# Will this change to a Trainium2 kernel pass its check?

The kernel runs 3 model parts in a row (falcon, hunyuan, whisper) on the 8 cores of one Trainium2 chip. It is written with Tile and Bass and kept as a source tree under src/, which a build step joins into one file. The check builds it, runs it in the instruction-level simulator with the race detector on, and compares the outputs with a reference. The source before the change passes.

## The change

~~~diff
--- a/src/common/layout.py
+++ b/src/common/layout.py
@@ -49,17 +49,21 @@
     mean=(3,), var=(4,), gps=(6, 7, 6), bps=(5,), xps=(6, 7),
     up=(0, 1, 2, 3, 4, 5), dn=(0, 1, 2, 3, 4, 0, 1, 2, 3, 4, 0, 1, 2, 3, 4, 0, 1, 0),
 )
-WHISPER = dict(memT=R1, w_up=R0, w_down=R2, w_coO=R0 + 22528, w_coC=R0 + 25088)
+WHISPER = dict(
+    mem0=R3 + 9856, mem1=R3 + 12416, **{f"mem{f}": R2 + 2560 * (f - 2) for f in range(2, 6)},
+    **{f"turned{f}": R2 + 10240 + 2560 * f for f in range(6)},
+    w_up=R0, w_down=R2, w_coO=R0 + 22528, w_coC=R0 + 25088,
+)
 WHISPER_EARLY = [(E1, R2), (E2, E3), (R4 + 9280, R4 + 17856)]
-WHISPER_BESIDE = [(R3, E2), (R1 + 15360, R1 + 16896), (R5, R5 + 11072), (R4 + 17856, R0), (R0 + 31744, R5),
-                  (R1 + 25344, R3), (R0 + 16896, R0 + 22528)]
+WHISPER_BESIDE = [(R3, E2), (R1, R1 + 16896), (R5, R5 + 11072), (R4 + 17856, R0), (R0 + 31744, R5), (R1 + 25344, R3),
+                  (R0 + 16896, R0 + 22528)]
 WHISPER_BEHIND = [(R1 + 16896, R1 + 25344), (R0 + 26368, R0 + 31744), (R0 + 12800, R0 + 16896), (R4, R4 + 9280),
                   (R2 + 12800, R2 + 16896), (R2 + 19712, R1)]
 WHISPER_KEPT = WHISPER_BESIDE + WHISPER_BEHIND
 WHISPER_BANKS = dict(
     lnA=(5,), hT=(7, 5), b_qkv=(2,), xres=(3,), qk=(6,), v=(7,),
     qkT=(5,), qkcT=(7,), s=(6, 5, 7), sPT=(6,), smix=(5,),
-    memT=(0, 1), kv=(2, 3, 4), kv_late=(6, 7),
+    kv=(2, 3, 4), kv_late=(6, 7),
     x=(5, 6), gram=(7,),
     cqrows=(0,), cqgb=(5,), cq=(7,), cqT=(7,), cqcT=(5,),
     cs=(0, 3), PT=(0, 3, 1, 4), norm=(0,), co=(2,), coc=(5,),
@@ -80,6 +84,9 @@
     _apart("hunyuan's first weights beside falcon's down phase", down + FALCON_KEPT + first)
     x = [(FALCON["outbuf"], FALCON["outbuf"] + 24 * KB)]
     x.append((FALCON["outbuf"] + 24 * KB, FALCON["outbuf"] + 32 * KB))
+    turned = _of(WHISPER, mem0=2560, mem1=2560, mem2=10240, turned0=15360)
+    _apart("whisper's frames beside hunyuan's self-attention", x[1:] + turned + _of(
+        HUNYUAN, zn=4096, wmod2=5632, z=4224, w_o=30976, w_cq=30976, wckv=5632, qT=24640) + EARLY + HUNYUAN_KEPT)
     norm = _of(HUNYUAN, hT=16896, zn=4096, z=4224, wmod2=5632, w_o=30976, wckv=5632, qT=8288)
     first = [span for span in first if span[1] <= R2 + 29920]
     first = [span for span in first if span[0] >= R2 + 16896 or span[1] <= R2]
@@ -88,9 +95,8 @@
               recv=33792, cAll=16896, rall=3072, x2tok=2112)
     _apart("whisper's first weights beside hunyuan's ffn", ffn + HUNYUAN_KEPT + WHISPER_EARLY)
     down = _of(HUNYUAN, part=8448, w_down=16896, hid=9216, t4=5632, o=2112, recv=33792, x2tok=2112)
-    down += _of(WHISPER, memT=15360)
     _apart("whisper's first stages beside hunyuan's down projection", down + HUNYUAN_KEPT + WHISPER_EARLY + WHISPER_BESIDE)
-    late = _of(WHISPER, memT=15360, w_up=12800, w_down=12800, w_coO=2560, w_coC=1280)
+    late = _of(WHISPER, w_up=12800, w_down=12800, w_coO=2560, w_coC=1280)
     outg = (HUNYUAN["outg"], HUNYUAN["outg"] + 2816)
     _apart("whisper's x beside its own tiles", late + WHISPER_KEPT + WHISPER_EARLY + [outg])
 
--- a/src/common/planner.py
+++ b/src/common/planner.py
@@ -115,20 +115,18 @@
     for word in words.split():
         jobs[word[0]](*map(int, word[1:]))
 class Background:
-    def __init__(self, stream, units, clash, mark):
-        self.stream, self.units, self.clash, self.mark = stream, units, clash, mark
-        self.evacuate, self.pending = None, ""
+    def __init__(self, stream, units, mark):
+        self.stream, self.units, self.mark, self.evacuate = stream, units, mark, None
         self.loads = []
     def run(self, names, load=True):
         for name in names.split():
-            assert not self.clash(self.pending, name), (self.pending, name)
             after = self.units.pop(name)()
             self.settle()
-            self.evacuate, self.pending = after, name
+            self.evacuate = after
             if self.loads and load:
                 self.stream.behind([self.loads.pop(0)], self.mark())
     def settle(self):
         if self.evacuate:
             self.evacuate()
-        self.evacuate, self.pending = None, ""
+        self.evacuate = None
 
--- a/src/hunyuan/ahead.py
+++ b/src/hunyuan/ahead.py
@@ -17,7 +17,7 @@
     k.start()
     k.m01 = k.keep("mall22", [128, 8, 22])
     return [k.m01]
-def plan_ahead(k, f, loaded):
+def plan_ahead(k, f, loaded, turned_frames):
     op, send = f.plan.op, f.plan.send
     f.plan.add_banks("tp", len(k.memory.banks["tp"]))
     alloc_stats(k)
@@ -54,9 +54,11 @@
             first = op(f"{tag}.{n}", {pe: (us, emit)}, deps, 52.5 + 0.1 * t0, opens="tp", scope="h_" + tag)
             done = op(f"{tag}.{n}.out", {engine: (us_out, out)}, [first], 4, closes=[first], scope="h_" + tag)
             turned[t0 // 2].append(done)
-    plan_qkv(k, f, op, turned, bias)
+    projected = plan_qkv(k, f, op, turned, bias)
     settled = f.settle("settle_parts", "all", f.copied[3, 3], 9.0, 8.5)
-    plan_text_kv(k, op, plan_loads(k, f, turned[NT // 2 - 1], settled), settled)
+    text, last = plan_loads(k, f, turned[NT // 2 - 1], settled)
+    plan_text_kv(k, op, text, settled)
+    turned_frames.plan(f, lambda: k.bank("tp", [128, 5, 128], BF, name="memT"), last, projected)
 def plan_text_kv(k, op, loaded, settled):
     at = lambda name, engine, us, emit, deps, prio, **kw: op(
         f"h_text.{name}", {engine: (us, emit)}, deps, prio, scope="h_text", **kw)
@@ -96,7 +98,7 @@
         ("w_cq", 4.0, w_cq, [*turned, f.down_pe[3, 0]]),
     ):
         last = ops[name] = f.load("h_" + name, size, emit, [last, *free], prio=61)
-    return ops["text"]
+    return ops["text"], ops["own_rows"]
 def plan_qkv(k, f, op, turned, bias):
     def alloc():
         alloc_norm(k)
@@ -133,4 +135,5 @@
             b = op(f"h_{tag}", {"pe": (0.27, scores)}, [out[t] for t in (i, 3)], 58, opens="tp", scope="h_" + tag)
             most = lambda u=u, i=i, s=s: max_of(k, k.units[u], i, 0, keys, s)
             op(f"h_{tag}.dve", {"dve": (0.62, most)}, [b], 6, closes=[b], scope="h_" + tag)
+    return a
 
--- a/src/hunyuan/plan.py
+++ b/src/hunyuan/plan.py
@@ -23,7 +23,7 @@
 def take_rows(k, outbuf, stored):
     k.x = [outbuf[t // 2].view(D, 4 * (t % 2), 4) for t in range(NT)]
     k.x_stored = stored
-def to_self_attention(k):
+def to_self_attention(k, frames):
     nc = k.nc
     k.Kall = k.keep("Kall", [128, 8, 2, M_TXT], BF, "early")
     k.Vall = k.keep("Vall", [128, 8, 2, 2, E + 1], BF, "early")
@@ -36,13 +36,18 @@
         mod_matvec(k, k.wm2, k.cols[0:KT], part2[:])
         k.exchange.broadcast(k.m2[:], part2[:], repeat="R p t -> S p R t")
         text_share(k)
-    self_attention(k, second, lambda: turn_vectors(k))
-def load_w_co(k, store):
+    def last():
+        turn_vectors(k)
+        frames.both(2, 0, 1)
+    self_attention(k, second, last)
+    frames.store(0, 1)
+def load_w_co(k, store, frames):
     k.stream.after_arrival("w_co", [], k.mixg[1][:])
     store()
+    frames.store(2, 3, 4, 5)
     k.wco = square(k, "w_co", rows_apart)
     k.stream.section("w_co", [k.wco.loads()])
-def to_x1(k):
+def to_x1(k, frames):
     nc = k.nc
     nc.scalar.preload_act_table_set("natural_log_exp_and_others")
     k.xpT = k.keep("xpT", [128, KT, OWN])
@@ -53,7 +58,8 @@
     mod_finish(k, k.m2[:], k.modT[:, 0:KT], k.vecT[:, 0:KT])
     residual_base(k)
     turn_mix(k, 0)
-    warm_pe(k, 3, 7)
+    for n, (f, half) in enumerate([(2, 1)] + [(f, half) for f in (3, 4, 5) for half in range(2)]):
+        frames.both(f, half, 4 + n % 2)
     turn_mix(k, 1)
     for g in range(0, KT, 4):
         o_group(k, g)
--- a/src/schedule.py
+++ b/src/schedule.py
@@ -8,18 +8,20 @@
 from src.whisper import plan as whisper
 from src.whisper.context import Whisper
 from src.whisper.loads import load_first as load_whisper
+from src.whisper.turned import Turned
 def run(program):
     f, h, w = Falcon(program), Hunyuan(program), Whisper(program)
+    frames = Turned(w)
     falcon.up_to_gelu(f)
     def ahead(*args):
         hunyuan.take_rows(h, f.outbuf, f.out)
-        return plan_ahead(h, *args)
+        plan_ahead(h, *args, frames)
     falcon.down_and_out(f, lambda: receive(h), lambda: hunyuan.plan_first(h), ahead)
-    hunyuan.to_self_attention(h)
-    hunyuan.load_w_co(h, lambda: falcon.store_last(f))
-    hunyuan.to_x1(h)
+    hunyuan.to_self_attention(h, frames)
+    hunyuan.to_x1(h, frames)
+    hunyuan.load_w_co(h, lambda: falcon.store_last(f), frames)
     hunyuan.to_x2(h)
-    hunyuan.ffn_up(h, load_next=lambda: load_whisper(w))
+    hunyuan.ffn_up(h, load_next=lambda: load_whisper(w, frames.spill))
     tiles = [*hunyuan.down_tiles(h), *whisper.receive_tiles(w)]
     program.exchange.open(Block(tiles, 13 + 20))
     whisper.take_rows(w, h.outg[0])
--- a/src/whisper/background.py
+++ b/src/whisper/background.py
@@ -1,32 +1,22 @@
 from src.common.base import ALU, BF, F32, block
 from src.common.evacuate import ACT, DVE, copy, shift
 from src.common.planner import Background
-from src.common.tensor import turn
 from src.whisper.config import HF, NF, NK
 from src.whisper.vectors import vector_units
 def background(k):
-    clash = lambda pending, name: pending[:1] == "T" and name[0] not in "TD" and pending[1] == name[1]
-    return Background(k.stream, kv_units(k), clash, lambda: k.last)
+    return Background(k.stream, kv_units(k), lambda: k.last)
 def kv_units(k):
     nc = k.nc
-    k.memT = k.at("memT", [128, NK, HF], BF)
     k.kn = k.keep("kn", [128, 2 * HF], BF)
     k.vn = k.keep("vn", [128, NF, 320], BF)
     k.b_ckf = k.keep("b_ckf", [128, 3])
     k.kv = "kv"
-    def transpose(f, half):
-        def unit():
-            pt = k.bank("memT", [128, 5, 128], BF)
-            k.last = turn(nc, [(pt[:, a, :], k.mem[f][:, 5 * half + a :: NK]) for a in range(5)], k.ident)
-            dst = k.memT[:, 5 * half : 5 * half + 5, block(f)]
-            return lambda: copy(nc, (DVE, ACT)[half], dst, pt[:])
-        return unit
     def k_heads(f, n):
         cell = {}
         dst, bias = k.kn[:, block(NF * n + f)], k.b_ckf[:, n : n + 1]
         cols = slice(192 * n, 192 * n + 128)
         def multiply(half):
-            of_mem = lambda a: k.memT[:, a, block(f)]
+            of_mem = lambda a: k.memT[f][:, a, :]
             k.last = k.w_ck.stationary(nc, cell["ps"][:], of_mem, cols, range(5 * half, 5 * half + 5))
         def first():
             cell["ps"] = k.bank(k.kv, [128, 128], F32)
@@ -45,7 +35,7 @@
             for a in range(NK):
                 for b in range(2):
                     nc.tensor.matmul(
-                        ps[64 * b : 64 * b + 64, :], lhsT=k.w_ck.row(a)[:, 128:192], rhs=k.memT[:, a, block(f + b)],
+                        ps[64 * b : 64 * b + 64, :], lhsT=k.w_ck.row(a)[:, 128:192], rhs=k.memT[f + b][:, a, :],
                         start=a == 0, stop=a == NK - 1,
                     )
             def out():
@@ -58,10 +48,10 @@
         cell = {}
         def first():
             cell["ps"] = ps = k.bank(k.kv, [128, 320], F32)
-            k.last = k.w_cv.moving(nc, ps[:], lambda a: k.memT[:, a, block(f)], ts=range(0, 5))
+            k.last = k.w_cv.moving(nc, ps[:], lambda a: k.memT[f][:, a, :], ts=range(0, 5))
         def second():
             ps = cell["ps"]
-            k.last = k.w_cv.moving(nc, ps[:], lambda a: k.memT[:, a, block(f)], ts=range(5, NK))
+            k.last = k.w_cv.moving(nc, ps[:], lambda a: k.memT[f][:, a, :], ts=range(5, NK))
             return lambda: nc.vector.tensor_tensor(out=k.vn[:, f, :], in0=ps[:], in1=k.b_cvb[:], op=ALU.add)
         return [first, second]
     k_bias, norms, own, v_bias = vector_units(k)
@@ -69,7 +59,6 @@
     for f in range(NF):
         v = v_block(f)
         for n in range(2):
-            units[f"T{f}{n}"] = transpose(f, n)
             for part, unit in zip(("a", "b", ""), k_heads(f, n)):
                 units[f"K{f}{n}{part}"] = unit
             units[f"V{f}{n}"] = v[n]
--- a/src/whisper/loads.py
+++ b/src/whisper/loads.py
@@ -5,20 +5,19 @@
 from src.whisper.config import CW, D, NF, NK, NM, UP
 def weight(k, name, cols, per=None, n=NK, **how):
     return Weight(k, name, rows_along(k.ins[name][:, :], n), n, cols, per, **how)
-def load_first(k):
+def load_first(k, spill):
     ins, early = k.ins, "early"
     k.w_qkv = [weight(k, "w_" + n, CW, frame=early) for n in "qkv"]
     k.w_ck = weight(k, "w_ck", 320, 5, frame=early)
-    k.mem = [k.ahead(f"mem{f}", [128, D], BF) for f in range(NF)]
+    k.memT = [k.ahead(f"memT{f}", [128, NK, 128], BF) for f in range(NF)]
     k.w_cv = weight(k, "w_cv", 320, 5, frame=early)
     k.w_oO = k.ahead("w_oO", [128, NC, CW], BF)
     k.w_oC = k.ahead("w_oC", [128, 2, CW], BF)
     k.w_cq = weight(k, "w_cq", CW, frame=early)
-    memr = ins["mem"][:, :].rearrange("(f p) d -> p f d", p=128)
     wo = ins["w_o"][:, :].rearrange("(i r) c -> r i c", r=320)
     mid = ins["w_o"][:, :].rearrange("(i r) c -> i r c", r=320)[:, 128:192].rearrange("i (s q) c -> i s (q c)", q=2)
     def mem(*fs):
-        return [Load(k.mem[f], [(k.mem[f][:], memr[:, f])]) for f in fs]
+        return [Load(k.memT[f], [(k.memT[f][:], spill[f])]) for f in fs]
     w_o = [Load(k.w_oO, [(k.w_oO[:, 0::2], wo[0:128]), (k.w_oO[:, 1::2], wo[192:320])])]
     w_o += [Load(k.w_oC, [(k.w_oC[:].rearrange("p q c -> p (q c)"), mid)])]
     w_qkv = [w.load(0) for w in k.w_qkv]
@@ -27,7 +26,7 @@
     k.stream.section("whisper", [vectors(k), w_qkv, mem(0) + k.w_ck.loads(), mem(1, 2)])
 def load_rest(k):
     k.stream.section("whisper_rest", k.rest)
-    k.first += [tile[:] for tile in (k.w_oO, *k.mem[1:])]
+    k.first += [tile[:] for tile in (k.w_oO, *k.memT[1:])]
 def vectors(k):
     rows = [
         ("rowsA", D, ("g_a", "b_a")), ("rowsB", D, ("g_c", "b_c", "g_m", "b_m")),
@@ -45,9 +44,9 @@
     k.w_coO = k.at("w_coO", [128, NC, CW], BF)
     k.w_coC = k.at("w_coC", [64, 4, CW], BF)
     wco = k.ins["w_co"][:, :].rearrange("(i r) c -> r i c", r=320)
-    k.w_up = weight(k, "w_up", UP, 1, whole=True)
+    k.w_up = weight(k, "w_up", UP, 2, whole=True)
     k.w_down = weight(k, "w_down", D, 1, NM, whole=True)
     co = [Load(k.w_coO, [(k.w_coO[:, 0::2], wco[0:128])]), Load(k.w_coO, [(k.w_coO[:, 1::2], wco[192:320])])]
     co += [Load(k.w_coC, [(k.w_coC[:], wco[128:192])])]
-    return co + k.w_up.loads() + k.w_down.loads(split=2)
+    return co + k.w_up.loads() + k.w_down.loads()
 
--- a/src/whisper/plan.py
+++ b/src/whisper/plan.py
@@ -72,58 +72,58 @@
     swap_c(k)
     project_qkv(k, 2)
     self_transposes(k)
-    run("T00 T01")
+    run("k_bias K00")
     self_scores(k, 0)
     self_scores(k, 1)
     evacuate_v(k)
-    run("k_bias K00a K01a D50")
+    run("K01 D50")
     self_softmax(k, 0)
     self_softmax(k, 1)
     self_mix_transpose(k, (0, 1))
     self_mix(k, (0, 1))
     gather_mixO(k)
-    run("K00b D51")
+    run("D51 K10")
     self_transposes_c(k)
-    run("T10")
+    run("D52")
     self_scores(k, 2)
-    run("T11 D52")
+    run("K11 K20")
     self_softmax(k, 2)
-    run("K01b T20")
+    run("K21")
     self_mix_transpose(k, (2,))
     self_mix(k, (2,))
     gather_mixC(k)
     row_tables(k)
     late_constants(k)
-    run("K10 K11 T21")
+    run("M0 K30")
     down.finish(3)
     down.store(1, 2, 3)
-    run("M0 own K20")
+    run("own K31")
     k.res1 = residual(k, k.xb, 4, 0, "res1")
-    o_projection(k, lambda: run("K21 T30"), lambda: run("T31"))
+    o_projection(k, lambda: run("M2"), lambda: run("K40"))
 def to_cross_mix(k, down):
     bg, run, warm = k.bg, k.bg.run, lambda n, bank: keep_warm(k, n, bank)
-    run("norms K30")
+    run("norms K41")
     down.finish(4)
-    run("T40 K31")
+    run("K50")
     fold_cq(k)
     down.finish(5)
     down.store(4, 5)
     bg.loads += late_weights(k)
-    run("T41 M2")
+    run("K51")
     spread_cq(k)
-    run("K40")
+    run("M4")
     swap_k(k, 0, 4)
     down.settle()
-    run("T50 T51 K41")
+    run("v_bias V00")
     cross_q(k)
-    run("K50 K51 M4 v_bias", load=False)
+    run("V01", load=False)
     swap_cq(k)
     cross_q_tiles(k)
     bg.settle()
     swap_k(k, 4, 6)
     k.kv = "kv_late"
     k.res2 = residual(k, k.x1f, 5, 2, "res2", more=6)
-    run("V00 V01 V10 V11")
+    run("V10 V11")
     bg.settle()
     swap_v(k, 0, 2)
     cross_scores(k, 0)
--- /dev/null
+++ b/src/whisper/turned.py
@@ -0,0 +1,39 @@
+from src.common.base import BF
+from src.common.evacuate import ACT, DVE, copy
+from src.common.planner import Later
+from src.common.stream import Load
+from src.common.tensor import turn
+from src.whisper.config import D, NF, NK
+class Turned:
+    def __init__(self, k):
+        self.k, self.mem, self.out, self.banks = k, {}, {}, {}
+        self.spill = k.nc.dram_tensor("whisper_mem_turned", [NF, 128, NK, 128], BF)
+    def load(self, *fs):
+        k, rows = self.k, self.k.ins["mem"][:, :].rearrange("(f p) d -> p f d", p=128)
+        for f in fs:
+            self.mem[f] = k.at(f"mem{f}", [128, D], BF)
+        k.stream.section(f"mem{fs[0]}", [[Load(self.mem[f], [(self.mem[f][:], rows[:, f])])] for f in fs])
+    def turn(self, f, half, bank):
+        turn(self.k.nc, [(bank[:, a, :], self.mem[f][:, 5 * half + a :: NK]) for a in range(5)], self.k.ident)
+    def copy(self, f, half, bank):
+        if half == 0:
+            self.out[f] = self.k.at(f"turned{f}", [128, NK, 128], BF)
+        copy(self.k.nc, (DVE, ACT)[half], self.out[f][:, 5 * half : 5 * half + 5, :], bank[:])
+    def both(self, f, half, at):
+        bank = self.k.bank("memT", [128, 5, 128], BF, at=at)
+        self.turn(f, half, bank)
+        self.copy(f, half, bank)
+    def store(self, *fs):
+        with self.k.nc.named_scope("store_turned"):
+            for f in fs:
+                self.k.nc.sync.dma_start(self.spill[f], self.out[f][:])
+    def plan(self, f, bank, after, free):
+        first = f.load("mem01", 0.7, lambda: self.load(0, 1), [after], prio=61)
+        f.load("mem25", 1.4, lambda: self.load(2, 3, 4, 5), [free], prio=61)
+        for t, half in ((0, 0), (0, 1), (1, 0), (1, 1)):
+            ps, name, us = Later(bank), f"memT{t}{half}", (0.5, 0.7)[half]
+            emit = lambda t=t, half=half, ps=ps: self.turn(t, half, ps.open())
+            a = f.op(name, {"pe": (0.7, emit)}, [first, free], 70, opens="tp", scope=name)
+            out = lambda t=t, half=half, ps=ps: self.copy(t, half, ps)
+            f.op(name + ".out", {(DVE, ACT)[half]: (us, out)}, [a], 7, closes=[a], scope=name)
+
~~~

## Review

The diff rewrites the WHISPER offsets in src/common/layout.py and drops the memT tile of whisper. From that hunk: where do R0 to R5, E1 to E3 and the HUNYUAN and FALCON tiles lie?

~~~text
$ cat -n src/common/layout.py | sed -n '1,80p'
1	KB = 1024
2	END = 207 * KB + 512
3	SHARED = (209920, END)
4	FALCON = dict(
5	    w_up0=0, w_up1=16 * KB,
6	    x_late=0,
7	    h_in=16 * KB,
8	    w_o=32 * KB,
9	    mix_in=48 * KB,
10	    outbuf=32 * KB,
11	    own=76 * KB,
12	    h2=64 * KB,
13	    x2=80 * KB,
14	    mix_src=88 * KB,
15	    x=92 * KB, xn=100 * KB, h=108 * KB, w_qkv=124 * KB, v=148 * KB, ka=153 * KB, qa=161 * KB, pt=169 * KB,
16	    mix=181 * KB, junk=182 * KB,
17	    w_up2=92 * KB, w_up3=108 * KB, w_down1=124 * KB, w_down2=140 * KB, recv=156 * KB, part=168 * KB,
18	    rest=181 * KB,
19	)
20	FALCON_KEPT = [(189 * KB, SHARED[0])]
21	FALCON_BANKS = dict(acc=(0, 1), s0=(2,), s1=(3,), st=(4,), pv=(6, 7))
22	R4 = 0
23	R0 = R4 + 24640
24	R5 = R0 + 32768
25	E1 = R5 + 13824
26	R2 = E1 + 21440
27	R1 = R2 + 34144
28	R3 = R1 + 30976
29	E2 = R3 + 16896
30	E3 = E2 + 23904
31	HUNYUAN = dict(
32	    wmod01=R2, bm01r=R2 + 11264, wqkv=R2 + 16896, bqkvr=R2 + 28512, cond=R2 + 29568, hrows=R2 + 29920,
33	    bqkv=R2 - 1056, sq=R2 - 1568, ss=R2 - 1184, hT=R2, zn=R2 + 30048, wmod2=R3, z=R3 + 5632,
34	    w_o=R1, w_cq=R0, w_co=R2, qT=R4, kT=R4 + 3072, V=R4 + 6144, pt=R4 + 8288, mix=R4 + 22112,
35	    memx=R0 + 8128, wckv=R5 + 8192,
36	    wmod345=R0, p=R4, cpt=R4 + 4096, mix2=R4 + 7168, mix2T=R4 + 9984, q2=R4 + 12096, x2b=R4 + 13632, csq=R4 + 15744,
37	    qc=R5, cT=R5 + 3072, x2rows=R5 + 5184, rall=R5 + 8000, x2tok=R5 + 11072, cAll=R3,
38	    w_up=R1, part=R1 + 16896, w_down=R0, gate=R0 + 16896, hid=R0 + 22528,
39	    t4=R4, o=R4 + 5632, xb=R4 + 7168, u3=R4 + 17856, recv=R2, outg=R2 + 16896,
40	)
41	EARLY = [(E1, R2 - 1568), (E2, E3)]
42	HUNYUAN_KEPT = [(E3, SHARED[0])]
43	HUNYUAN_BANKS = dict(
44	    condT=(5,), modps=(6, 7, 3), b01ps=(5,), bqkvps=(6,), turnh=(4,), turnv=(0,),
45	    tp=(4, 5, 6, 7),
46	    se=(0, 1, 2, 0, 1, 5), s=(0, 1), st=(2, 4), row=(7,), pv=(6,),
47	    xot=(1, 2), mxt=(3,), acc=(0, 1, 2),
48	    cacc=(0, 1), cs=(3, 4, 7, 3, 0, 1, 4, 7), css=(2,), ctp=(5,), cpv=(6,), m2t=(2,), coacc=(0, 1, 7),
49	    mean=(3,), var=(4,), gps=(6, 7, 6), bps=(5,), xps=(6, 7),
50	    up=(0, 1, 2, 3, 4, 5), dn=(0, 1, 2, 3, 4, 0, 1, 2, 3, 4, 0, 1, 2, 3, 4, 0, 1, 0),
51	)
52	WHISPER = dict(memT=R1, w_up=R0, w_down=R2, w_coO=R0 + 22528, w_coC=R0 + 25088)
53	WHISPER_EARLY = [(E1, R2), (E2, E3), (R4 + 9280, R4 + 17856)]
54	WHISPER_BESIDE = [(R3, E2), (R1 + 15360, R1 + 16896), (R5, R5 + 11072), (R4 + 17856, R0), (R0 + 31744, R5),
55	                  (R1 + 25344, R3), (R0 + 16896, R0 + 22528)]
56	WHISPER_BEHIND = [(R1 + 16896, R1 + 25344), (R0 + 26368, R0 + 31744), (R0 + 12800, R0 + 16896), (R4, R4 + 9280),
57	                  (R2 + 12800, R2 + 16896), (R2 + 19712, R1)]
58	WHISPER_KEPT = WHISPER_BESIDE + WHISPER_BEHIND
59	WHISPER_BANKS = dict(
60	    lnA=(5,), hT=(7, 5), b_qkv=(2,), xres=(3,), qk=(6,), v=(7,),
61	    qkT=(5,), qkcT=(7,), s=(6, 5, 7), sPT=(6,), smix=(5,),
62	    memT=(0, 1), kv=(2, 3, 4), kv_late=(6, 7),
63	    x=(5, 6), gram=(7,),
64	    cqrows=(0,), cqgb=(5,), cq=(7,), cqT=(7,), cqcT=(5,),
65	    cs=(0, 3), PT=(0, 3, 1, 4), norm=(0,), co=(2,), coc=(5,),
66	    upgb=(4,), x2t=(7,), up=(0, 1, 2, 3, 4), dn=(7, 5, 0), ln3=(6,), red=(4,),
67	)
68	def _apart(what, spans):
69	    spans = sorted(spans)
70	    for (_, end), (start, _) in zip(spans, spans[1:]):
71	        assert end <= start, (what, end, start)
72	def _of(places, **sizes):
73	    return [(places[key], places[key] + size) for key, size in sizes.items()]
74	def check():
75	    for kept in (FALCON_KEPT, HUNYUAN_KEPT + EARLY, WHISPER_KEPT + WHISPER_EARLY):
76	        _apart("spans of a layer", kept + [SHARED])
77	    down = _of(FALCON, w_up0=32 * KB, outbuf=32 * KB, h2=12 * KB, own=3 * KB, x2=8 * KB, w_down1=32 * KB,
78	               recv=24 * KB, rest=8 * KB)
79	    first = _of(HUNYUAN, wmod01=11264, bm01r=5632, wqkv=11616, bqkvr=1056, cond=352, hrows=192, bqkv=1056, sq=384, ss=128)
80	    _apart("hunyuan's first weights beside falcon's down phase", down + FALCON_KEPT + first)
~~~

The diff edits the schedule order in src/whisper/plan.py, names whole K units in place of the K halves, and places v_bias and M units anew. From that hunk: which units stand where in the unchanged text?

~~~text
$ cat -n src/whisper/plan.py | sed -n '50,129p'
50	    run, warm = k.bg.run, lambda n, bank=4: keep_warm(k, n, bank)
51	    down.tile(0)
52	    down.tile(1)
53	    k.lnA, out = feature_columns(k, k.rowsA, "lnA", "lnA", F32)
54	    out()
55	    qkv_bias(k)
56	    down.finish(0)
57	    load_rest(k)
58	    down.tile(2)
59	    down.finish(1)
60	    more_constants(k)
61	    down.tile(3)
62	    ln1_normalize(k)
63	    run("D40 D41")
64	    ln1_transpose(k)
65	    run("D42")
66	    out = residual_columns(k)
67	    project_qkv(k, 0)
68	    project_qkv(k, 1)
69	    out()
70	    down.finish(2)
71	    evacuate_qk(k)
72	    swap_c(k)
73	    project_qkv(k, 2)
74	    self_transposes(k)
75	    run("T00 T01")
76	    self_scores(k, 0)
77	    self_scores(k, 1)
78	    evacuate_v(k)
79	    run("k_bias K00a K01a D50")
80	    self_softmax(k, 0)
81	    self_softmax(k, 1)
82	    self_mix_transpose(k, (0, 1))
83	    self_mix(k, (0, 1))
84	    gather_mixO(k)
85	    run("K00b D51")
86	    self_transposes_c(k)
87	    run("T10")
88	    self_scores(k, 2)
89	    run("T11 D52")
90	    self_softmax(k, 2)
91	    run("K01b T20")
92	    self_mix_transpose(k, (2,))
93	    self_mix(k, (2,))
94	    gather_mixC(k)
95	    row_tables(k)
96	    late_constants(k)
97	    run("K10 K11 T21")
98	    down.finish(3)
99	    down.store(1, 2, 3)
100	    run("M0 own K20")
101	    k.res1 = residual(k, k.xb, 4, 0, "res1")
102	    o_projection(k, lambda: run("K21 T30"), lambda: run("T31"))
103	def to_cross_mix(k, down):
104	    bg, run, warm = k.bg, k.bg.run, lambda n, bank: keep_warm(k, n, bank)
105	    run("norms K30")
106	    down.finish(4)
107	    run("T40 K31")
108	    fold_cq(k)
109	    down.finish(5)
110	    down.store(4, 5)
111	    bg.loads += late_weights(k)
112	    run("T41 M2")
113	    spread_cq(k)
114	    run("K40")
115	    swap_k(k, 0, 4)
116	    down.settle()
117	    run("T50 T51 K41")
118	    cross_q(k)
119	    run("K50 K51 M4 v_bias", load=False)
120	    swap_cq(k)
121	    cross_q_tiles(k)
122	    bg.settle()
123	    swap_k(k, 4, 6)
124	    k.kv = "kv_late"
125	    k.res2 = residual(k, k.x1f, 5, 2, "res2", more=6)
126	    run("V00 V01 V10 V11")
127	    bg.settle()
128	    swap_v(k, 0, 2)
129	    cross_scores(k, 0)
~~~

The lines of src/whisper/plan.py showed the old run lists from line 63 to 126; the new lists use K00, K01 and M0 in another order. src/common/layout.py lines 21 to 67 gave the bases and banks. From the background hunk: what do the K, M and V units read, and when is each evacuated?

~~~text
$ cat -n src/whisper/background.py | sed -n '1,80p'
1	from src.common.base import ALU, BF, F32, block
2	from src.common.evacuate import ACT, DVE, copy, shift
3	from src.common.planner import Background
4	from src.common.tensor import turn
5	from src.whisper.config import HF, NF, NK
6	from src.whisper.vectors import vector_units
7	def background(k):
8	    clash = lambda pending, name: pending[:1] == "T" and name[0] not in "TD" and pending[1] == name[1]
9	    return Background(k.stream, kv_units(k), clash, lambda: k.last)
10	def kv_units(k):
11	    nc = k.nc
12	    k.memT = k.at("memT", [128, NK, HF], BF)
13	    k.kn = k.keep("kn", [128, 2 * HF], BF)
14	    k.vn = k.keep("vn", [128, NF, 320], BF)
15	    k.b_ckf = k.keep("b_ckf", [128, 3])
16	    k.kv = "kv"
17	    def transpose(f, half):
18	        def unit():
19	            pt = k.bank("memT", [128, 5, 128], BF)
20	            k.last = turn(nc, [(pt[:, a, :], k.mem[f][:, 5 * half + a :: NK]) for a in range(5)], k.ident)
21	            dst = k.memT[:, 5 * half : 5 * half + 5, block(f)]
22	            return lambda: copy(nc, (DVE, ACT)[half], dst, pt[:])
23	        return unit
24	    def k_heads(f, n):
25	        cell = {}
26	        dst, bias = k.kn[:, block(NF * n + f)], k.b_ckf[:, n : n + 1]
27	        cols = slice(192 * n, 192 * n + 128)
28	        def multiply(half):
29	            of_mem = lambda a: k.memT[:, a, block(f)]
30	            k.last = k.w_ck.stationary(nc, cell["ps"][:], of_mem, cols, range(5 * half, 5 * half + 5))
31	        def first():
32	            cell["ps"] = k.bank(k.kv, [128, 128], F32)
33	            multiply(0)
34	        def second():
35	            multiply(1)
36	            ps = cell["ps"]
37	            return lambda: shift(nc, (DVE, ACT)[n], dst, ps[:], bias)
38	        def whole():
39	            first()
40	            return second()
41	        return first, second, whole
42	    def k_middle(f):
43	        def unit():
44	            ps = k.bank(k.kv, [128, 128], F32)
45	            for a in range(NK):
46	                for b in range(2):
47	                    nc.tensor.matmul(
48	                        ps[64 * b : 64 * b + 64, :], lhsT=k.w_ck.row(a)[:, 128:192], rhs=k.memT[:, a, block(f + b)],
49	                        start=a == 0, stop=a == NK - 1,
50	                    )
51	            def out():
52	                for b in range(2):
53	                    half = slice(64 * b, 64 * b + 64)
54	                    shift(nc, ACT, k.kco[0:64, block(f + b)], ps[half, :], k.b_ckf[half, 2:3])
55	            return out
56	        return unit
57	    def v_block(f):
58	        cell = {}
59	        def first():
60	            cell["ps"] = ps = k.bank(k.kv, [128, 320], F32)
61	            k.last = k.w_cv.moving(nc, ps[:], lambda a: k.memT[:, a, block(f)], ts=range(0, 5))
62	        def second():
63	            ps = cell["ps"]
64	            k.last = k.w_cv.moving(nc, ps[:], lambda a: k.memT[:, a, block(f)], ts=range(5, NK))
65	            return lambda: nc.vector.tensor_tensor(out=k.vn[:, f, :], in0=ps[:], in1=k.b_cvb[:], op=ALU.add)
66	        return [first, second]
67	    k_bias, norms, own, v_bias = vector_units(k)
68	    units = dict(k_bias=k_bias, norms=norms, own=own, v_bias=v_bias)
69	    for f in range(NF):
70	        v = v_block(f)
71	        for n in range(2):
72	            units[f"T{f}{n}"] = transpose(f, n)
73	            for part, unit in zip(("a", "b", ""), k_heads(f, n)):
74	                units[f"K{f}{n}{part}"] = unit
75	            units[f"V{f}{n}"] = v[n]
76	        if f % 2 == 0:
77	            units[f"M{f}"] = k_middle(f)
78	    return units
79	def swap_k(k, lo, hi):
80	    at = block(lo, hi - lo)
~~~

The plan hunk moves own, norms, v_bias, k_bias and swap_k between the units. The lines read so far do not show which of them read kn or b_ckf. Where are these names made and used in src/whisper?

~~~text
$ grep -rnE 'k\.kn\b|b_ckf|vector_units|def (own|norms|swap_k|k_bias|v_bias|late_weights|late_constants|row_tables|fold_cq|spread_cq)|b_cvb|\.mark|k\.last\b|"memT"|k\.mem\b|whole=' src
src/hunyuan/cross.py:30:    turn(k.nc, [(tq[0:E, h, i, :], k.kn[i][:, h, :]) for i in range(2) for h in range(2)], k.ident)
src/hunyuan/cross.py:34:    k.memT = k.keep("memT", [128, 8, M_TXT], BF, "early")
src/hunyuan/cross.py:35:    k.kz, k.kn = ([k.keep(f"{name}{i}", [128, 2, E], dtype, "early") for i in range(2)] for name, dtype in (("kz", F32), ("kn", BF)))
src/hunyuan/norm2.py:38:def own_gate(k):
src/hunyuan/ahead.py:76:        normed.append(at(f"norm{i}", "dve", 0.3, lambda i=i, cell=cell: rms_apply(k, k.kz[i][:], cell["ss"], k.kn[i][:]), [c], 5))
src/whisper/cross_attn.py:8:def fold_cq(k):
src/whisper/cross_attn.py:12:    k.last = nc.tensor.matmul(rows[:], lhsT=k.second[:], rhs=k.b_cq[:], start=False, stop=True)
src/whisper/cross_attn.py:20:def spread_cq(k):
src/whisper/cross_attn.py:74:            parts = [((k.QA, k.QB)[j], k.kn[:, bass.ds(k.k_at + at, hi - lo)]), (k.QC, k.kco[:, at : at + hi - lo])]
src/whisper/mlp.py:112:    no_order(k.tc, own, k.mark["cleared"], "ordered through rstd")
src/whisper/project.py:64:    k.mark[name + "s"] = k.exchange.cc.last_trigger
src/whisper/plan.py:161:    k.stream.behind(k.bg.loads, k.mark["x2s"])
src/whisper/vectors.py:29:def late_constants(k):
src/whisper/vectors.py:33:    k.mark["cleared"] = k.nc.gpsimd.memset(k.OUT[:], 0.0)
src/whisper/vectors.py:34:def row_tables(k):
src/whisper/vectors.py:68:def own_columns(k, m):
src/whisper/vectors.py:70:def vector_units(k):
src/whisper/vectors.py:72:    def k_bias():
src/whisper/vectors.py:78:        return lambda: copy(nc, DVE, k.b_ckf[:], ps[:])
src/whisper/vectors.py:79:    def norms():
src/whisper/vectors.py:82:    def own():
src/whisper/vectors.py:91:    def v_bias():
src/whisper/vectors.py:94:        k.b_cvb = k.keep("b_cv_bc", [128, 320], BF)
src/whisper/vectors.py:95:        return lambda: copy(nc, ACT, k.b_cvb[:], ps[:])
src/whisper/loads.py:12:    k.mem = [k.ahead(f"mem{f}", [128, D], BF) for f in range(NF)]
src/whisper/loads.py:21:        return [Load(k.mem[f], [(k.mem[f][:], memr[:, f])]) for f in fs]
src/whisper/loads.py:30:    k.first += [tile[:] for tile in (k.w_oO, *k.mem[1:])]
src/whisper/loads.py:44:def late_weights(k):
src/whisper/loads.py:48:    k.w_up = weight(k, "w_up", UP, 1, whole=True)
src/whisper/loads.py:49:    k.w_down = weight(k, "w_down", D, 1, NM, whole=True)
src/whisper/background.py:6:from src.whisper.vectors import vector_units
src/whisper/background.py:9:    return Background(k.stream, kv_units(k), clash, lambda: k.last)
src/whisper/background.py:12:    k.memT = k.at("memT", [128, NK, HF], BF)
src/whisper/background.py:13:    k.kn = k.keep("kn", [128, 2 * HF], BF)
src/whisper/background.py:15:    k.b_ckf = k.keep("b_ckf", [128, 3])
src/whisper/background.py:19:            pt = k.bank("memT", [128, 5, 128], BF)
src/whisper/background.py:20:            k.last = turn(nc, [(pt[:, a, :], k.mem[f][:, 5 * half + a :: NK]) for a in range(5)], k.ident)
src/whisper/background.py:26:        dst, bias = k.kn[:, block(NF * n + f)], k.b_ckf[:, n : n + 1]
src/whisper/background.py:30:            k.last = k.w_ck.stationary(nc, cell["ps"][:], of_mem, cols, range(5 * half, 5 * half + 5))
src/whisper/background.py:54:                    shift(nc, ACT, k.kco[0:64, block(f + b)], ps[half, :], k.b_ckf[half, 2:3])
(53 lines in all)
~~~

src/whisper/background.py lines 25 to 41 showed that a K unit returns its evacuation with b_ckf as bias, and src/whisper/vectors.py line 78 writes b_ckf. V00 now sits in bank kv before cross_q. Which banks and operands do k_bias, own and v_bias take?

~~~text
$ cat -n src/whisper/vectors.py | sed -n '26,97p'
26	        nc.vector.tensor_reduce(
27	            out=k.every16[:], in_=k.ident[:].rearrange("p (r s) -> p s r", s=16), axis=AXX, op=ALU.add
28	        )
29	def late_constants(k):
30	    k.minus_half = k.consts.minus_half(k.nc.gpsimd)
31	    for t in (k.kco, k.kcr):
32	        k.nc.gpsimd.memset(t[64:128, :], 0.0)
33	    k.mark["cleared"] = k.nc.gpsimd.memset(k.OUT[:], 0.0)
34	def row_tables(k):
35	    nc = k.nc
36	    k.sel = k.keep("sel", [120, 2, 128], BF)
37	    k.tok = k.keep("tok", [120, 2, T], BF)
38	    k.tokC = k.keep("tokC", [120, TC], BF)
39	    nc.gpsimd.memset(k.sel[:], 1.0)
40	    nc.gpsimd.memset(k.tok[:], 0.0)
41	    nc.gpsimd.memset(k.tokC[:], 0.0)
42	    def select(ap, op, fill, base, mult, step):
43	        n = ap.shape[1]
44	        nc.gpsimd.affine_select(
45	            out=ap, in_=ap, compare_op=op, fill=fill, base=base, pattern=[[step, n]], channel_multiplier=mult
46	        )
47	    for j, n in enumerate((NA, NB)):
48	        select(k.sel[:, j, 0:64], ALU.is_ge, 0.0, n - 1, -1, 0)
49	        select(k.sel[:, j, 64:128], ALU.is_ge, 0.0, -n, 1, 0)
50	        cols = k.tok[:, j, 0:NA] if j == 0 else k.tok[:, j, NA:T]
51	        select(cols, ALU.not_equal, 1.0, 0, 1, -1)
52	        select(cols, ALU.not_equal, 1.0, -n, 1, -1)
53	    select(k.tokC[:], ALU.not_equal, 1.0, -2 * NB, 1, -1)
54	def qkv_bias(k):
55	    nc = k.nc
56	    ps = k.bank("b_qkv", [T, 3, CW], F32)
57	    spread_row(nc, ps[:], k.ones, k.b_qkv[:].rearrange("p (n c) -> p n c", n=3))
58	    k.b_qkvb = k.keep("b_qkv_bc", [T, 3, CW], BF)
59	    copy(nc, ACT, k.b_qkvb[:], ps[:])
60	def feature_columns(k, rows, name, key, dtype):
61	    nc = k.nc
62	    n = rows.shape[0]
63	    ps = k.bank(key, [128, NK, n], F32)
64	    for a in range(NK):
65	        nc.tensor.matmul(ps[:, a, :], lhsT=rows[:, a::NK], rhs=k.ident[:n, :n], start=True, stop=True)
66	    cols = k.keep(name, [128, NK, n], dtype)
67	    return cols, lambda: copy(nc, DVE, cols[:], ps[:])
68	def own_columns(k, m):
69	    return bass.ds(k.col0 + m, CW // 2, 2)
70	def vector_units(k):
71	    nc = k.nc
72	    def k_bias():
73	        ps = k.bank(k.kv, [128, 3], F32)
74	        for n in range(2):
75	            to_column(nc, ps[:, n : n + 1], k.b_ck[:, 192 * n : 192 * n + 128], k.ones)
76	        for lo in (0, 64):
77	            to_column(nc, ps[lo : lo + 64, 2:3], k.b_ck[:, 128:192], k.ones)
78	        return lambda: copy(nc, DVE, k.b_ckf[:], ps[:])
79	    def norms():
80	        k.lnB, out = feature_columns(k, k.rowsB, "lnB", k.kv, BF)
81	        return out
82	    def own():
83	        ps = k.bank(k.kv, [80, 2, 7], F32)
84	        for m in range(2):
85	            nc.tensor.matmul(
86	                ps[:, m, 0:4], lhsT=k.rowsB[:, own_columns(k, m)], rhs=k.ident[:4, :4], start=True, stop=True
87	            )
88	            nc.tensor.matmul(ps[:, m, 4:7], lhsT=k.rowsO[:, m::2], rhs=k.ident[:3, :3], start=True, stop=True)
89	        k.own = k.keep("own", [80, 2, 7])
90	        return lambda: copy(nc, DVE, k.own[:], ps[:])
91	    def v_bias():
92	        ps = k.bank(k.kv, [128, 320], F32)
93	        spread_row(nc, ps[:], k.ones, k.b_cv[:])
94	        k.b_cvb = k.keep("b_cv_bc", [128, 320], BF)
95	        return lambda: copy(nc, ACT, k.b_cvb[:], ps[:])
96	    return k_bias, norms, own, v_bias
~~~

The diff drops the clash assertion in Background and routes PE work through Later and f.op. Which order does Background.run give to a unit and to the evacuation before it?

~~~text
$ cat -n src/common/planner.py | sed -n '60,134p'
60	        for tag in o.opens:
61	            slot = self.slots[tag][self.turn[tag]]
62	            if slot is None:
63	                return None
64	            ready = max(ready, slot)
65	        return max(ready, self.clock.get(eng, 0.0))
66	    def _pick(self, avail):
67	        first, able = {}, {}
68	        for o in avail:
69	            found = [(s + cost, s, eng) for eng, (cost, _) in o.ways.items() if (s := self._start(o, eng)) is not None]
70	            if found:
71	                _, start, eng = min(found)
72	                able.setdefault(eng, []).append((start, o))
73	                first[eng] = min(first.get(eng, start), start)
74	        assert able, "planner: every available op waits for a PSUM bank, such as " + avail[0].name
75	        eng = min(first, key=first.get)
76	        start, o = min(
77	            ((start, o) for start, o in able[eng] if start <= first[eng] + 0.02), key=lambda so: (so[1].prio, so[1].seq)
78	        )
79	        return o, eng, start
80	    def run(self):
81	        waits, users, avail, held = {}, {}, [], {}
82	        for o in self.ops:
83	            pending = [d for d in o.deps if d.end is None]
84	            for d in pending:
85	                users.setdefault(d, []).append(o)
86	            if pending:
87	                waits[o] = len(pending)
88	            else:
89	                avail.append(o)
90	        self.ops = []
91	        while avail:
92	            o, eng, start = self._pick(avail)
93	            avail.remove(o)
94	            for tag in o.opens:
95	                turn = self.turn[tag]
96	                held[o, tag], self.slots[tag][turn] = turn, None
97	                self.turn[tag] = (turn + 1) % len(self.slots[tag])
98	            cost, emit = o.ways[eng]
99	            o.engine, o.end = eng, start + cost
100	            self.clock[eng] = o.end
101	            self.log.append((start, o.end, eng, o.name))
102	            o.last = emit()
103	            if o.pace:
104	                wait_for(self.tc, o.last, o.pace.last, "pacing")
105	            for opener, tag in o.closes:
106	                assert (opener, tag) in held, f"planner: {o.name} closes {opener.name}, which holds no bank"
107	                self.slots[tag][held.pop((opener, tag))] = o.end + SEM_US
108	            for u in users.get(o, ()):
109	                waits[u] -= 1
110	                if not waits[u]:
111	                    del waits[u]
112	                    avail.append(u)
113	        assert not waits, "planner: unreachable ops, such as " + next(iter(waits)).name
114	def in_order(words, jobs):
115	    for word in words.split():
116	        jobs[word[0]](*map(int, word[1:]))
117	class Background:
118	    def __init__(self, stream, units, clash, mark):
119	        self.stream, self.units, self.clash, self.mark = stream, units, clash, mark
120	        self.evacuate, self.pending = None, ""
121	        self.loads = []
122	    def run(self, names, load=True):
123	        for name in names.split():
124	            assert not self.clash(self.pending, name), (self.pending, name)
125	            after = self.units.pop(name)()
126	            self.settle()
127	            self.evacuate, self.pending = after, name
128	            if self.loads and load:
129	                self.stream.behind([self.loads.pop(0)], self.mark())
130	    def settle(self):
131	        if self.evacuate:
132	            self.evacuate()
133	        self.evacuate, self.pending = None, ""
~~~

The diff moves after_arrival and section of w_co behind to_x1 and adds DRAM stores and loads of spill. Where does the stream issue its loads, and what waits does it give a section, an arrival and a load behind a mark?

~~~text
$ cat -n src/common/stream.py | sed -n '1,80p'
1	from typing import NamedTuple
2	from src.common.ordering import hold, wait_for
3	RING = 24
4	class Load(NamedTuple):
5	    tile: object
6	    parts: list
7	    queue: object = None
8	def rows_of(ap):
9	    return ap.rearrange("(o n) -> o n", o=1)
10	class Stream:
11	    def __init__(self, tc):
12	        self.tc, self.nc = tc, tc.nc
13	        self.ring = [tc.alloc_semaphore(f"stream{i}") for i in range(RING)]
14	        self.turn = 0
15	    def _sem(self):
16	        self.turn += 1
17	        return self.ring[(self.turn - 1) % RING]
18	    def section(self, name, plan):
19	        nc, sems = self.nc, [self._sem() for _ in plan]
20	        total = [16 * sum(len(load.parts) for load in group) for group in plan]
21	        done = {(sem, n): [load.tile for load in group] for sem, n, group in zip(sems, total, plan)}
22	        assert len({sem.num for sem, _ in done}) == len(done), "a section takes more semaphores than the ring has"
23	        with nc.named_scope("load_" + name), self.tc.tile_critical(name="load_" + name, done=done):
24	            for sem, group in zip(sems, plan):
25	                for load in group:
26	                    for out, src in load.parts:
27	                        (load.queue or nc.sync).dma_start(out=out, in_=src).then_inc(sem, 16)
28	    def plain(self, *loads, queue=None):
29	        last = None
30	        for load in loads:
31	            for out, src in load.parts:
32	                last = (load.queue or queue or self.nc.sync).dma_start(out=out, in_=src)
33	        return last
34	    def after_arrival(self, name, loads, ap):
35	        with self.nc.named_scope("load_" + name):
36	            hold(self.nc.sync, ap)
37	            self.plain(*loads)
38	    def behind(self, loads, inst):
39	        for n, load in enumerate(loads):
40	            first = self.plain(load)
41	            if n == 0:
42	                wait_for(self.tc, first, inst, "keep bulk loads out of the exchange's way")
~~~

src/common/stream.py lines 13 to 27 showed a ring of 24 semaphores, one per group, and lines 34 to 42 the hold and the wait on the mark. Where are at, ahead, keep, bank, ident and start defined?

~~~text
$ grep -rnE 'def (at|ahead|keep|bank|start|ident|load|settle|op|hold|wait_for|store_last|turn|release|open|finish|warm_pe|keep_warm|ring|place|tile)\b|ident =|whole' src
src/hunyuan/ffn.py:68:    def tile(self, tt):
src/hunyuan/ffn.py:72:    def finish(self, tt):
src/hunyuan/ffn.py:86:    def settle(self):
src/hunyuan/context.py:9:    def start(self):
src/hunyuan/context.py:13:def warm_pe(k, n, b):
src/whisper/plan.py:43:def start(k):
src/whisper/loads.py:48:    k.w_up = weight(k, "w_up", UP, 1, whole=True)
src/whisper/loads.py:49:    k.w_down = weight(k, "w_down", D, 1, NM, whole=True)
src/whisper/background.py:38:        def whole():
src/whisper/background.py:41:        return first, second, whole
src/whisper/context.py:13:    def ahead(self, name, shape, dtype):
src/whisper/context.py:17:def keep_warm(k, n, bank):
src/schedule.py:14:    def ahead(*args):
src/common/arena.py:12:    def tile(self, name, shape, dtype, offset):
src/common/arena.py:15:    def bank(self, name, shape, dtype, bank):
src/common/arena.py:26:    def tile(self, name, shape, dtype):
src/common/arena.py:50:    def at(self, key, shape, dtype, name=None, plus=0):
src/common/arena.py:52:    def keep(self, name, shape, dtype, frame=None):
src/common/arena.py:56:    def ring(self, key, shape, dtype, n=1, frame=None):
src/common/arena.py:62:    def bank(self, key, shape, dtype, at=None, name=None):
src/common/tensor.py:9:def turn(nc, moves, ident):
src/common/constants.py:7:        self.ident = self.frame.tile("ident", [P, P], BF)
src/common/vectors.py:15:    def load(self):
src/common/vectors.py:17:    def turn(self, k, ps):
src/common/weights.py:9:    def __init__(self, k, key, src, n, cols, per=None, whole=False, plus=0, name=None, frame=None):
src/common/weights.py:12:        def place(t0, m):
src/common/weights.py:16:        one, self.chunks = place(0, n) if whole else None, []
src/common/weights.py:19:            tile = one if whole else place(t0, m)
src/common/weights.py:20:            self.chunks.append((tile, tile[:, t0 : t0 + m, :] if whole else tile[:], t0, m))
src/common/weights.py:24:    def load(self, i, queue=None, cols=None):
src/common/exchange.py:32:    def open(self, block):
src/common/exchange.py:112:    def settle(self, name):
src/common/context.py:25:        self.consts, self.core, self.ident = program.consts, program.core, program.consts.ident
src/common/context.py:30:    def keep(self, name, shape, dtype=F32, frame=None):
src/common/context.py:32:    def ring(self, key, shape, dtype, n=1, frame=None):
src/common/planner.py:20:    def open(self):
src/common/planner.py:36:    def op(self, name, ways, deps=(), prio=0, opens=None, closes=(), lag=SEM_US, pace=None, scope=None):
src/common/planner.py:49:    def load(self, name, mbytes, emit, deps=(), prio=0, pace=None):
src/common/planner.py:53:    def settle(self, name, group, sent, us, prio):
src/common/planner.py:130:    def settle(self):
(52 lines in all)
~~~

The first load of frames is planned behind own_rows, and mem25 behind projected, at offset R2 where hT also lies by src/common/layout.py line 33. Which operations precede own_rows, and which one does plan_qkv now return as projected?

~~~text
$ cat -n src/hunyuan/ahead.py | sed -n '62,137p'
62	        f"h_text.{name}", {engine: (us, emit)}, deps, prio, scope="h_text", **kw)
63	    memory = at("alloc", "dve", 0.1, lambda: alloc_text(k), [settled], 4)
64	    turned, normed = [], []
65	    for g in range(2):
66	        tp = Later(lambda: k.bank("tp", [128, 4, 256], BF, name="ttp"))
67	        a = at(f"turn{g}", "pe", 0.55, lambda g=g, tp=tp: text_turn(k, g, tp.open()), [loaded, memory], 59, opens="tp")
68	        turned.append(at(f"turned{g}", "dve", 0.65, lambda g=g, tp=tp: text_turned(k, g, tp), [a], 5, closes=[a]))
69	    for i in range(2):
70	        kv, cell = Later(lambda: k.bank("tp", [128, 2, SL], F32, name="kv")), {}
71	        def scale(i=i, cell=cell):
72	            cell["ss"] = rms_scale(k, k.kz[i][:])
73	        a = at(f"kv{i}", "pe", 1.45, lambda i=i, kv=kv: text_kv(k, i, kv.open()), turned, 59, opens="tp")
74	        b = at(f"bias{i}", "dve", 0.6, lambda i=i, kv=kv: text_bias(k, i, kv), [a], 5, closes=[a])
75	        c = at(f"rms{i}", "act", 0.9, scale, [b], 5)
76	        normed.append(at(f"norm{i}", "dve", 0.3, lambda i=i, cell=cell: rms_apply(k, k.kz[i][:], cell["ss"], k.kn[i][:]), [c], 5))
77	    tq = Later(lambda: k.bank("tp", [128, 2, 2, 128], BF, name="tkn"))
78	    a = at("gain", "pe", 0.3, lambda: text_gain(k, tq.open()), normed, 59, opens="tp")
79	    at("gained", "act", 0.75, lambda: text_gained(k, tq), [a], 5, closes=[a])
80	def plan_loads(k, f, turned, settled):
81	    def w_o():
82	        k.wo = square(k, "w_o", lambda src: rows_along(src, KT))
83	        k.stream.section("w_o", [k.wo.loads()])
84	    def w_cq():
85	        k.wcq = square(k, "w_cq", rows_apart)
86	        k.stream.section("w_cq", [k.wcq.loads()])
87	    def small():
88	        k.wm2, plan_m2 = plan_wmod(k, "wmod2", 22 * 128, 11 * 128)
89	        k.stream.section("first", [plan_m2, plan_late_vectors(k)])
90	    def text():
91	        k.stream.section("text", [plan_text(k)])
92	    last, ops = f.stored[2][1], {}
93	    for name, size, emit, free in (
94	        ("small", 0.6, small, [f.down_pe[3, 2]]), ("text", 2.6, text, []), ("w_o", 4.0, w_o, []),
95	        ("own_rows", 0.3, lambda: load_own_rows(k, k.nc.sync), [settled]),
96	        ("w_cq", 4.0, w_cq, [*turned, f.down_pe[3, 0]]),
97	    ):
98	        last = ops[name] = f.load("h_" + name, size, emit, [last, *free], prio=61)
99	    return ops["text"]
100	def plan_qkv(k, f, op, turned, bias):
101	    def alloc():
102	        alloc_norm(k)
103	        alloc_heads(k)
104	        alloc_attention(k)
105	    ready = op("alloc", {"dve": (1.4, alloc)}, [f.down_pe[3, 3]], 4, scope="h_alloc")
106	    out = {}
107	    for tt in range(NT):
108	        tag, where = f"qkv{tt}", ("s0", "s1")[tt % 2]
109	        at = lambda what, engine, us, emit, deps, prio, tag=tag, **kw: op(
110	            f"h_{tag}.{what}", {engine: (us, emit)}, deps, prio, scope="h_" + tag, **kw)
111	        qk, vv = Later(lambda: f.acc("acc", (128, 2, SL), name="qk")), Later(lambda w=where: f.acc(w, (128, SL), name="vv"))
112	        tq, cell = Later(lambda: k.bank("tp", [128, 4, 128], BF, name="tq")), {}
113	        def matmul(tt=tt, qk=qk, vv=vv):
114	            qkv_matmul(k, tt, qk.open(), vv.open())
115	        def bias_out(tt=tt, qk=qk, vv=vv, cell=cell):
116	            cell["z"] = k.z.next()
117	            qkv_bias(k, tt, qk.tile, vv.tile, cell["z"])
118	        def scale(cell=cell):
119	            cell["ss"] = rms_scale(k, cell["z"][:])
120	        def apply(cell=cell):
121	            cell["zn"] = k.zn.next()
122	            rms_apply(k, cell["z"][:], cell["ss"], cell["zn"][:, :, 0:E])
123	        a = at("mm", "pe", 2.95, matmul, [*turned[tt // 2], ready], 60 + tt, opens=("acc", where))
124	        b = at("bias", "dve", 0.85, bias_out, [a, bias], 4, closes=[(a, "acc"), (a, where)])
125	        c = at("rms", "act", 1.65, scale, [b], 4)
126	        d = at("norm", "dve", 0.5, apply, [c], 3)
127	        e = at("turn", "pe", 0.3, lambda tq=tq, cell=cell: qk_turn(k, cell["zn"], tq.open()), [d], 52, opens="tp")
128	        out[tt] = at("out", "act", 0.8, lambda tt=tt, tq=tq: qk_out(k, tt, tq), [e], 3, closes=[e])
129	    for n in range(2):
130	        for i in range(3):
131	            u, s, tag, keys = n, Later(lambda: k.bank("tp", [128, 512], F32, name="se")), f"max{n}{i}", range(0, 512)
132	            scores = lambda u=u, i=i, s=s: scores_of(k, k.units[u], i, keys, s.open())
133	            b = op(f"h_{tag}", {"pe": (0.27, scores)}, [out[t] for t in (i, 3)], 58, opens="tp", scope="h_" + tag)
134	            most = lambda u=u, i=i, s=s: max_of(k, k.units[u], i, 0, keys, s)
135	            op(f"h_{tag}.dve", {"dve": (0.62, most)}, [b], 6, closes=[b], scope="h_" + tag)
~~~

src/hunyuan/ahead.py showed own_rows behind settled and line 123 the matmul that the diff returns as projected. The grep placed at, keep, ring and bank in src/common/arena.py. How is a tile placed on its bytes or its bank, and how is a frame filled?

~~~text
$ cat -n src/common/arena.py | sed -n '1,80p'
1	from src.common.base import bytes_of
2	from src.common.layout import END
3	BANK = 2048
4	class Arena:
5	    def __init__(self, tc, stack):
6	        self.sbuf = stack.enter_context(tc.sbuf_pool(name="arena", bufs=1))
7	        self.psum = stack.enter_context(tc.psum_pool(name="banks", bufs=1))
8	        self.serial = 0
9	    def _name(self, name):
10	        self.serial += 1
11	        return f"{name}_{self.serial}"
12	    def tile(self, name, shape, dtype, offset):
13	        assert offset + bytes_of(shape, dtype) <= END, (name, shape, offset)
14	        return self.sbuf.tile(list(shape), dtype, name=self._name(name), offset=offset)
15	    def bank(self, name, shape, dtype, bank):
16	        return self.psum.tile(list(shape), dtype, name=self._name(name), offset=BANK * bank)
17	class Frame:
18	    def __init__(self, arena, spans):
19	        self.arena, self.spans = arena, [list(span) for span in spans]
20	    def take(self, size):
21	        for span in self.spans:
22	            if span[0] + size <= span[1]:
23	                span[0] += size
24	                return span[0] - size
25	        raise MemoryError(f"{size} bytes, left: {self.spans}")
26	    def tile(self, name, shape, dtype):
27	        return self.arena.tile(name, shape, dtype, self.take(bytes_of(shape, dtype)))
28	class Ring:
29	    def __init__(self, arena, name, shape, dtype, offset=0, n=1, banks=None):
30	        self.arena, self.name, self.shape, self.dtype = arena, name, shape, dtype
31	        self.offset, self.banks, self.turn = offset, banks, 0
32	        self.n = n if banks is None else len(banks)
33	    def next(self):
34	        k, self.turn = self.turn % self.n, self.turn + 1
35	        if self.banks is not None:
36	            return self.arena.bank(self.name, self.shape, self.dtype, self.banks[k])
37	        return self.arena.tile(self.name, self.shape, self.dtype, self.offset + k * bytes_of(self.shape, self.dtype))
38	class Turns:
39	    def __init__(self, tiles):
40	        self.tiles, self.turn = tiles, 0
41	    def next(self):
42	        self.turn += 1
43	        return self.tiles[(self.turn - 1) % len(self.tiles)]
44	class Memory:
45	    def __init__(self, arena, places, kept, banks, **frames):
46	        self.arena, self.places, self.banks = arena, places, banks
47	        self.kept = Frame(arena, kept)
48	        self.frames = {name: Frame(arena, spans) for name, spans in frames.items()}
49	        self.taken = dict.fromkeys(banks, 0)
50	    def at(self, key, shape, dtype, name=None, plus=0):
51	        return self.arena.tile(name or key, shape, dtype, self.places[key] + plus)
52	    def keep(self, name, shape, dtype, frame=None):
53	        return self.frame(frame).tile(name, shape, dtype)
54	    def frame(self, name):
55	        return self.kept if name is None else self.frames[name]
56	    def ring(self, key, shape, dtype, n=1, frame=None):
57	        if key in self.banks:
58	            return Ring(self.arena, key, shape, dtype, banks=self.banks[key])
59	        if key in self.places:
60	            return Ring(self.arena, key, shape, dtype, self.places[key], n)
61	        return Ring(self.arena, key, shape, dtype, self.frame(frame).take(n * bytes_of(shape, dtype)), n)
62	    def bank(self, key, shape, dtype, at=None, name=None):
63	        if at is None:
64	            banks = self.banks[key]
65	            at = banks[self.taken[key] % len(banks)]
66	            self.taken[key] += 1
67	        return self.arena.bank(name or key, shape, dtype, at)
~~~

The diff moves load_w_co behind to_x1 and puts turns on banks 1, 4 and 5 into both stages of src/hunyuan/plan.py. What do these stages read and allocate between the old and the new place of the hold on mixg[1]?

~~~text
$ cat -n src/hunyuan/plan.py | sed -n '1,80p'
1	from src.common.base import ACTF, ALU, BF, F32, block
2	from src.common.evacuate import spread
3	from src.common.exchange import Block
4	from src.common.handover import Rows
5	from src.common.weights import Weight, rows_apart
6	from src.hunyuan.attention import self_attention
7	from src.hunyuan.config import D, E, H, HALF, HID, HT, KT, M_TXT, NT, OWN, SL
8	from src.hunyuan.context import warm_pe
9	from src.hunyuan.cross import (
10	    alloc_cross, co_part, cq_group, cq_norm, cross_scores, cross_turn, cross_values, text_share, turn_mix2,
11	)
12	from src.hunyuan.ffn import alloc_ffn, prepare_up, up_first, up_second
13	from src.hunyuan.mod import mod_finish, mod_matvec, plan_wmod
14	from src.hunyuan.norm2 import centre, deviation, gate_rows, own_gate, residual_rows, split_gate
15	from src.hunyuan.oproj import o_group, residual_base, square, turn_mix
16	from src.hunyuan.qkv import plan_wqkv
17	from src.hunyuan.vectors import plan_early_vectors, turn_vectors
18	def plan_first(k):
19	    k.wm01, plan_m01 = plan_wmod(k, "wmod01", 0, 22 * 128, pieces=2)
20	    vectors = plan_early_vectors(k)
21	    plan = [vectors[0:2], plan_m01[0:1], plan_m01[1:2], plan_m01[2:], vectors[2:], plan_wqkv(k)]
22	    return 3.0, lambda: k.stream.section("hunyuan", plan)
23	def take_rows(k, outbuf, stored):
24	    k.x = [outbuf[t // 2].view(D, 4 * (t % 2), 4) for t in range(NT)]
25	    k.x_stored = stored
26	def to_self_attention(k):
27	    nc = k.nc
28	    k.Kall = k.keep("Kall", [128, 8, 2, M_TXT], BF, "early")
29	    k.Vall = k.keep("Vall", [128, 8, 2, 2, E + 1], BF, "early")
30	    k.mixg = [k.keep(f"mixg{hf}", [HALF, 8, SL], BF, "early") for hf in range(2)]
31	    k.m2, k.m345 = (k.keep(f"mall{n}", [128, 8, n]) for n in (11, 33))
32	    k.exchange.open(Block([k.m2, k.Kall, k.Vall, *k.mixg], 5))
33	    k.cols = [block(j) for j in range(33)]
34	    part2 = k.keep("part2", [128, 11])
35	    def second():
36	        mod_matvec(k, k.wm2, k.cols[0:KT], part2[:])
37	        k.exchange.broadcast(k.m2[:], part2[:], repeat="R p t -> S p R t")
38	        text_share(k)
39	    self_attention(k, second, lambda: turn_vectors(k))
40	def load_w_co(k, store):
41	    k.stream.after_arrival("w_co", [], k.mixg[1][:])
42	    store()
43	    k.wco = square(k, "w_co", rows_apart)
44	    k.stream.section("w_co", [k.wco.loads()])
45	def to_x1(k):
46	    nc = k.nc
47	    nc.scalar.preload_act_table_set("natural_log_exp_and_others")
48	    k.xpT = k.keep("xpT", [128, KT, OWN])
49	    k.x1T = k.keep("x1T", [128, KT, OWN], F32, "early")
50	    k.x1b = k.keep("x1b", [128, KT, OWN], BF, "early")
51	    k.mixT = k.keep("mixT", [128, KT, OWN], BF, "early")
52	    k.u = k.ring("u", [128, 4, OWN], F32, 2, "early")
53	    mod_finish(k, k.m2[:], k.modT[:, 0:KT], k.vecT[:, 0:KT])
54	    residual_base(k)
55	    turn_mix(k, 0)
56	    warm_pe(k, 3, 7)
57	    turn_mix(k, 1)
58	    for g in range(0, KT, 4):
59	        o_group(k, g)
60	def to_x2(k):
61	    nc = k.nc
62	    k.rstd = k.keep("rstd", [128, OWN])
63	    k.qc = k.at("qc", [E, H, OWN], BF)
64	    k.cT = k.at("cT", [128, 2, KT, HALF], BF)
65	    k.x2rows = k.at("x2rows", [OWN, D], BF)
66	    k.rall = k.at("rall", [128, 8, OWN], F32)
67	    k.x2tok = k.at("x2tok", [128, NT, SL], BF)
68	    k.cAll = [k.at("cAll", [128, 8, KT, HALF], BF, plus=8448 * hf) for hf in range(2)]
69	    k.exchange.open(Block([k.m345, *k.cAll, k.rall, k.x2tok], 6))
70	    k.x2T = k.xpT
71	    alloc_cross(k)
72	    q2 = [cq_group(k, 0)]
73	    b0 = k.vcol["b_co"]
74	    nc.vector.tensor_tensor(k.x1T[:], k.x1T[:], spread(k.vecT[:, b0:b0 + KT], OWN), ALU.add)
75	    q2.append(cq_group(k, 1))
76	    cq_norm(k, 0, q2[0])
77	    q2.append(cq_group(k, 2))
78	    cq_norm(k, 1, q2[1])
79	    p, pt = [cross_scores(k, 0)], []
80	    q2.append(cq_group(k, 3))
~~~

src/common/arena.py showed tiles placed by fixed offset and bank, and to_x1 does not name wco, wcq or m345. Two PSUM windows stay open: bank 1 at the last callback of self_attention, and V00 in bank kv across cross_q. Which lines fix banks by hand or call last and warm?

~~~text
$ grep -rnE 'keep_warm\(|warm\(|[^_]last\(\)|, last|then\(\)|after\(\)|warm_pe\(|at=[0-9b]|k\.bank\("(s|se|pv|st|row|xot|cq|cqT|cqcT|turnv|cqgb)"|ring\("(s|se|pv|st|row|xot)"|def (self_attention|cross_q|o_projection|project_kv|cross_q_tiles)' src
src/hunyuan/plan.py:56:    warm_pe(k, 3, 7)
src/hunyuan/plan.py:94:    warm_pe(k, 2, 2)
src/hunyuan/plan.py:107:    warm_pe(k, 1, 4)
src/hunyuan/vectors.py:68:    ps = k.bank("turnv", [128, 96], BF)
src/hunyuan/attention.py:9:    k.sps = k.ring("s", [128, 512], F32)
src/hunyuan/attention.py:10:    k.stps = k.ring("st", [128, 2, 512], F32)
src/hunyuan/attention.py:30:    row = k.bank("row", [128, 384], F32)
src/hunyuan/attention.py:47:        u["pv"] = k.bank("pv", [128, 3, E + 1], F32)
src/hunyuan/attention.py:56:def self_attention(k, second, last):
src/hunyuan/attention.py:70:            score_max(k, k.units[n], i, 1, range(512, T), k.bank("se", [128, 512], F32))
src/hunyuan/ffn.py:21:        w, s, last = k.wup.row(kt), k.s3[:, kt, :], kt == KT - 1
src/hunyuan/ffn.py:22:        accumulate(nc, [(k.bps[:, ht, :], w[:, block(ht)], s, ht == 0 and kt == 0, last) for ht in range(HT)])
src/hunyuan/context.py:13:def warm_pe(k, n, b):
src/hunyuan/context.py:14:    k.warm(n, b, k.ones)
src/hunyuan/oproj.py:24:        tp = k.bank("xot", [128, 8, OWN], BF)
src/whisper/cross_attn.py:11:    k.w_cq.moving(nc, rows[:], lambda a: k.lnB[:, a, 0:2], last=False)
src/whisper/cross_attn.py:22:    ps = k.bank("cqgb", [T, 2, CW], F32)
src/whisper/cross_attn.py:27:def cross_q(k):
src/whisper/cross_attn.py:29:    ps = k.bank("cq", [T, CW], F32)
src/whisper/cross_attn.py:45:def cross_q_tiles(k):
src/whisper/cross_attn.py:47:    pt = k.bank("cqT", [128, T], BF)
src/whisper/cross_attn.py:55:def cross_qc_tile(k):
src/whisper/cross_attn.py:57:    ptc = k.bank("cqcT", [64, TC], F32)
src/whisper/cross_attn.py:122:def cross_mix(k, tiles, last=False):
src/whisper/mlp.py:13:        k.w_up.stationary(nc, k.upgb_ps[:, m, :], lambda a: k.lnB[:, a, 2:4], slice(m, None, NM), last=False)
src/whisper/mlp.py:95:    k.drain.run("down", [k.hid, k.w_down.chunks[0][0]], last)
src/whisper/project.py:26:def o_projection(k, waiting, meanwhile):
src/whisper/project.py:54:        row, last = raw[:, m, :], m == 1
src/whisper/project.py:55:        accumulate(nc, [(gr[:, 0:T], row, row, m == 0, last), (gr[:, T : T + 1], row, k.ones[0:80, 0:1], False, last)])
src/whisper/plan.py:50:    run, warm = k.bg.run, lambda n, bank=4: keep_warm(k, n, bank)
src/whisper/plan.py:104:    bg, run, warm = k.bg, k.bg.run, lambda n, bank: keep_warm(k, n, bank)
src/whisper/plan.py:148:    warm(1, 6)
src/whisper/plan.py:152:    warm(1, 6)
src/whisper/plan.py:153:    cross_mix(k, [(0, 5), (1, 5)], last=True)
src/whisper/plan.py:157:    keep_warm(k, 6, 6)
src/whisper/plan.py:159:    co_projection(k, lambda: keep_warm(k, 2, 3))
src/whisper/plan.py:163:    keep_warm(k, 4, 6)
src/whisper/plan.py:167:    keep_warm(k, 6, 5)
src/whisper/self_attn.py:59:        k.s_ps = [k.bank("s", [T, T], F32) for _ in range(2)]
src/whisper/self_attn.py:66:        k.s_ps.append(k.bank("s", [T, T], F32))
(64 lines in all)
~~~

The last grep answered the bank question in part: whisper's visible warm calls stand at lines 148 to 167 of src/whisper/plan.py, behind V01, and cross_q takes key cq, bank 7. It did not show the body of self_attention around last, so bank 1 there stays open. What does the check of the changed kernel return?

## Verdict

1. The change turns the frames of mem during the hunyuan layer, stores them in DRAM and loads them back as memT tiles. Whisper's T units and the clash assertion go.
2. Bias order: k_bias returns the copy into b_ckf (vectors.py 78), and Background.run settles it when K00 has been emitted (planner.py 122 to 133). The shift of K00 with that bias (background.py 37) comes at K01, so the write precedes the read.
3. Bank ring kv (2, 3, 4): k_bias, K00, K01, K10 and so on leave v_bias in bank 2 and V00 in bank 3. cross_q uses cq, bank 7. v_bias is settled when V00 runs.
4. swap_k(0, 4): M4 has settled K51 and the earlier units; M4 itself is settled before swap_k(4, 6). Norms is settled by K41, before fold_cq reads lnB.
5. Bytes: mem2 to mem5 and turned0, turned1 lie in hT (R2 to R2+16896). Their planned load and copies depend on the last projection (ahead.py 123). mem0 and mem1 follow own_rows, which follows settled.
6. DRAM: the stores and the spill loads are both on nc.sync. The w_co load lies over the turned tiles and likely waits for the stores; Tile's own tracking was not read.
7. Still open: bank 1 at last in self_attention, the reuse of the 24 stream semaphores, and the first-fit places at R1. Bank 1 and the places at R1 likely hold, because Tile likely orders overlapping tiles; the reuse of the semaphores likely holds too. The likely outcome is a pass.

Forecast: passes.

## The check

~~~text
tile_stack_falcon_hunyuan_whisper.py: 52 modules, 3566 lines
Relative error of output 0 in the simulator: 4.741e-03
Relative error of output 1 in the simulator: 5.486e-03
Relative error of output 2 in the simulator: 7.072e-03
1 passed
~~~

## What the pass rests on

The check passed, with relative errors from 4.741e-03 to 7.072e-03. It did not show why. Background.run emits the earlier evacuation behind the next unit's matmuls, so the list order decides whether b_ckf is written before K00 reads it. What does the check return when the two names are swapped?

The new list names k_bias before K00, so the settle inside K00 emits the DVE copy into b_ckf before K01 emits the shift of K00 that takes b_ckf as bias. With the names swapped, the settle inside k_bias emits that shift first, while the copy into b_ckf comes only at K01. No earlier writer of b_ckf stood in the grep over src/. The shift should then read bytes that nothing has written through that tile, and the check should report an uninitialized read.

~~~diff
--- a/src/whisper/plan.py
+++ b/src/whisper/plan.py
@@ -72,7 +72,7 @@
     swap_c(k)
     project_qkv(k, 2)
     self_transposes(k)
-    run("k_bias K00")
+    run("K00 k_bias")
     self_scores(k, 0)
     self_scores(k, 1)
     evacuate_v(k)
~~~

Bad read: the kernel likely builds, and the run likely stops at the shift of K00 in src/whisper/background.py with an uninitialized or conflicting read of b_ckf, on the DVE.

~~~text
tile_stack_falcon_hunyuan_whisper.py: 52 modules, 3566 lines
E   concourse.bass_interp.WorkerFailure: Worker process crashed during simulation: 1 (exit code 1), 2 (exit code 1), 3 (exit code 1), 4 (exit code 1), 5 (exit code 1), 6 (exit code 1), 7 (exit code 1), 8 (exit code 1)
E   Worker 1 raised RuntimeError: Attempt to read data for sbuf tensor b_ckf_753_14686 (id: 448) accessed memory that's potentially conflicting with
E     - w_up_613_12539 (debug: Some(OpDebugInfo(OpDebugInfoData { op_name: None, tensorizer_id: None, filename: Some("tile_stack_falcon_hunyuan_whisper.py"), lineno: Some(138), bass_funcname: Some("common_arena__Arena.tile"), kernel_name: Some("test_tile_stack_falcon_hunyuan_whisper:timed_kernel"), 
E    [len(self.mem_ids) = 540]
E   caused by RuntimeError: in instruction I-15818: OpDebugInfo(OpDebugInfoData { op_name: None, tensorizer_id: None, filename: Some("tile_stack_falcon_hunyuan_whisper.py"), lineno: Some(233), bass_funcname: Some("common_evacuate__shift"), kernel_name: Some("test_tile_stack_falcon_hunyuan_whisper:timed_kernel"), 
E   (The other workers' errors are in this exception's `raised`, and on stderr.)
1 failed
~~~

## Why

In src/common/planner.py, Background.run emits a unit, then settles the evacuation left by the unit before it. With "k_bias K00" in src/whisper/plan.py, the copy into b_ckf is emitted when K00 runs, and the shift of K00, which takes b_ckf as bias, at K01. That kernel passed. With "K00 k_bias" the shift was emitted first, and worker 1 raised an error in common_evacuate__shift: the read of b_ckf met bytes potentially conflicting with w_up. This isolates the order of that pair only; the DRAM stores and reloads, the new SBUF places, bank 1 and the stream semaphores are not isolated.

In the source before the change and in the version that passed, the copy into b_ckf was emitted before the first shift that reads it; with that shift emitted first, the check failed.

Read before the verdict: src/common/layout.py:1-80, src/whisper/plan.py:50-129, src/whisper/background.py:1-80, src/whisper/vectors.py:26-97, src/common/planner.py:60-134, src/common/stream.py:1-80, src/hunyuan/ahead.py:62-137, src/common/arena.py:1-80, src/hunyuan/plan.py:1-80.
